# Will this change to a Trainium2 kernel pass its check?

The kernel runs 3 model parts in a row (tinystar, lstm, stablelm) on the 8 cores of one Trainium2 chip. It is written with Tile and Bass and kept as a source tree under src/, which a build step joins into one file. The check builds it, runs it in the instruction-level simulator with the race detector on, and compares the outputs with a reference. The source before the change passes.

## The change

~~~diff
--- a/src/duet.py
+++ b/src/duet.py
@@ -44,8 +44,8 @@
         return piece
     def stored(self, *tensors):
         return lambda s: s.hold(s.dve, s.stated + 1, *tensors)
-    def own_inputs(self, i):
-        return lambda s: project.own_columns(s, self.c, self.ls, s.dve, i)
+    def own_inputs(self, s):
+        project.own_columns(s, self.c, self.ls, s.dve)
     def own_rows(self, *steps):
         def piece(s):
             for i, n in enumerate(steps):
@@ -83,25 +83,25 @@
     def turned_mix(self, half):
         return lambda s: self.decode.turn(s, half)
     def ahead(self):
-        return {0: {FORGET: (self.warm(3),)}, 2: {FORGET: (self.own_rows(1),), IN: (self.first_rows(1),)}, 5: {FORGET: (self.weigh(1),)},
+        return {0: {FORGET: (self.warm(6),)}, 2: {FORGET: (self.own_rows(1),), IN: (self.first_rows(1),)}, 5: {FORGET: (self.weigh(1),)},
                 7: {FORGET: (self.taken(1),), CELL: (self.total(0), self.total(1)), OUT: (self.turned_mix(0), self.turned_mix(1))}}
     def turned(self, s):
         heads.turned(s, self.arena, self.c, self.sl)
     def pieces(self):
         low, high, y0, y1 = (0, 1), (2, 3), list(self.outputs.y0.values()), self.outputs.y1
         return (
-            (self.second_drive, self.pump(2), self.drive(1, low), self.warm(2), self.turn(9)),
-            (self.own_inputs(0), self.pump(2), self.drive(1, high), self.own_rows(0), self.first_rows(0), self.drive(2, low), self.decode.prepare,
+            (self.second_drive, self.pump(2), self.drive(1, low), self.turn(6)),
+            (self.drive(1, high), self.own_inputs, self.pump(2), self.drive(2, low), self.own_rows(0), self.first_rows(0), self.warm(3, 7), self.decode.prepare,
              self.turn(3)),
-            (self.pump(3), self.drive(2, high), self.drive(3, low + high), self.warm(4, 7), self.own_inputs(1), self.fold(1), self.own_inputs(2)),
+            (self.pump(3), self.drive(2, high), self.drive(3, low + high), self.warm(4, 7), self.turn(3)),
             (self.pump(2), self.turned, self.fold(2), self.qkv(0), self.qkv(1), self.rotate, self.stored(y0[0])),
             (self.own_columns, self.pump(2), self.queries, self.scores(0), self.pump(1), self.rows(0), self.new_scores, self.scores(1), self.weigh(0),
-             self.rows(1)),
+             self.rows(1), self.stored(y0[1])),
             (self.pump(2), self.scores(2), self.scores(3), self.rows(2), self.spread(0), self.rows(3), self.weigh(2), self.qkv(2), self.mixed(0), self.weigh(3),
-             self.spread(1), self.stored(y0[1])),
+             self.spread(1), self.stored(y0[2])),
             (self.pump(3), self.mixed(1), self.spread(2), self.own_rows(3), self.spread(3), self.mixed(2), self.taken(0), self.decode.new_share, self.mixed(3),
-             self.stored(y0[2])),
-            (self.own_rows(2, 4, 5, 6), self.stored(y0[3], y1[0])),
+             self.stored(y0[3])),
+            (self.own_rows(2, 4, 5, 6), self.stored(y1[0])),
         )
     def sends(self):
         ls, sl, out = self.ls, self.sl, self.outputs
@@ -110,19 +110,18 @@
         mixes = [lambda h=h: self.exchange.gather(sl.mixall[h][:].rearrange("p r u b -> p r (u b)"), sl.mixt[h][:].rearrange("p u b -> p (u b)"))
                  for h in range(2)]
         ahead = {2: [lambda: self.exchange.gather(sl.x[:], ls.first[:])], 7: mixes}
-        behind = ([lambda: start.send_inputs(ls, self.exchange, 2)], first(0), [], first(1) + store(0), first(2, 0), first(3) + store(1), store(2),
-                  store(3) + [lambda: out.store_rows(0, act=True)])
+        behind = (first(0), first(1), [], first(2) + store(0), first(3, 0) + store(1), store(2), store(3), [lambda: out.store_rows(0, act=True)])
         return [(ahead.get(n, []), b) for n, b in enumerate(behind)]
     def run(self, outputs):
         self.outputs = outputs
         lanes, arena, c, ls, sl, ahead = self.lanes, self.arena, self.c, self.ls, self.sl, self.ahead()
-        for i in range(2):
-            start.send_inputs(ls, self.exchange, i)
+        start.send_inputs(ls, self.exchange)
         with Section(lanes, "start_state") as s:
             start.start_state(s, arena, c, ls)
             for n in (1, 2):
                 heads.shift(s, arena, c, sl, n, 1 + n)
             c.table(s, Act.Exp)
+            heads.fold(s, sl, 1)
         for n, (pieces, sends) in enumerate(zip(self.pieces(), self.sends())):
             steps.run(lanes, arena, c, ls, n, self.stream, self.exchange, pieces, sends, ahead.get(n, {}))
             if n == 2:
--- a/src/lstm/cell.py
+++ b/src/lstm/cell.py
@@ -1,5 +1,5 @@
 from src.common.types import P, Act, Alu
-from src.lstm.config import CELL, FORGET, FT, IN, KT, OUT, SEQS, sent
+from src.lstm.config import CELL, FORGET, FT, IN, KT, OUT, SEQS
 PAIR = (0, 1, 0, 2)
 ORDER = (FORGET, IN, CELL, OUT)
 def gate(arena, i, t, q):
@@ -21,7 +21,7 @@
                 last = nc.tensor.matmul(out, lhsT=p.w_in[:, k, q * P:(q + 1) * P], rhs=p.inputs(2 * i + t, k), start=i > 0 and q == IN and k == 0,
                                         stop=False, skip_group_check=True)
     s.pe.mark(last)
-    s.done(s.pe, p.w_in, *(p.xt[sent(2 * i + t)[0]] for t in steps), arena.pairs[PAIR[i]])
+    s.done(s.pe, p.w_in, *(p.xt[min(2 * i + t, 1)] for t in steps), arena.pairs[PAIR[i]])
 def back(s, arena, p, i, t, q, state):
     for k in range(KT):
         last = s.lanes.nc.tensor.matmul(gate(arena, i, t, q), lhsT=p.w_back[:, k, q * P:(q + 1) * P], rhs=state[:, k, :],
--- a/src/lstm/config.py
+++ b/src/lstm/config.py
@@ -3,10 +3,5 @@
 FT = 6
 FIRST_I, PER = 32, 12
 IN, FORGET, CELL, OUT = range(4)
-AHEAD = (2, 2, 4)
-def sent(n):
-    i = 0
-    while n >= AHEAD[i]:
-        n, i = n - AHEAD[i], i + 1
-    return i, n
+AHEAD = (1, STEPS - 1)
 
--- a/src/lstm/plan.py
+++ b/src/lstm/plan.py
@@ -1,10 +1,10 @@
 from src.common.types import BF16, F32, P
 from src.common.norm import STATS
-from src.lstm.config import AHEAD, FT, HID, KT, PER, SEQS, STEPS, sent
+from src.lstm.config import AHEAD, FT, HID, KT, PER, SEQS, STEPS
 class Plan:
     def inputs(self, n, k):
-        i, at = sent(n)
-        return self.xt[i][:].rearrange("p r (n f b) -> p n f r b", f=FT, b=PER)[:, at, k]
+        src = self.xt[0] if n == 0 else self.xt[1]
+        return src[:].rearrange("p r (n f b) -> p n f r b", f=FT, b=PER)[:, max(n - 1, 0), k]
     def __init__(self, arena):
         early = arena.region("act", skip=3072)
         self.xt = [early.take(f"ls_xt{i}", [P, 8, n * FT * PER], BF16) for i, n in enumerate(AHEAD)]
@@ -12,11 +12,7 @@
         self.state = [act.take(f"ls_state{i}", [P, KT, SEQS], BF16) for i in range(STEPS)]
         h0t = act.at
         self.h0t = act.take("ls_h0t", [P, KT, SEQS], BF16)
-        at = h0t
-        self.xown = []
-        for i, n in enumerate(AHEAD):
-            self.xown.append(arena.place(f"ls_xown{i}", [P, n, SEQS], BF16, at))
-            at += n * SEQS * 2
+        self.xown = arena.place("ls_xown", [P, STEPS, SEQS], BF16, h0t)
         act = arena.region("act", skip=36 * 1024)
         self.send = [act.take(f"ls_send{i}", [P, SEQS], BF16) for i in range(2)]
         self.cell = [act.take(f"ls_cell{i}", [P, SEQS], F32) for i in range(2)]
--- a/src/lstm/project.py
+++ b/src/lstm/project.py
@@ -2,31 +2,27 @@
 from src.common import moves
 from src.common.norm import beside, features
 from src.common.types import P
-from src.lstm.config import FT, KT, PER, SEQS, sent
+from src.lstm.config import AHEAD, FT, KT, PER, SEQS
 FIRST = (slice(0, SEQS), slice(SEQS, P))
-def own_columns(s, c, p, lane, i):
+def own_columns(s, c, p, lane):
     copy = s.lanes.nc.scalar.copy if lane is s.act else s.lanes.nc.vector.tensor_copy
-    src = p.xt[i][:].rearrange("p r (n f b) -> p n f r b", f=FT, b=PER)[:, :, bass.ds(c.pid % FT, 1)]
-    out = p.xown[i][:].rearrange("p n (f r b) -> p n f r b", f=1, r=8)
-    lane.mark(copy(out, src))
-    s.give(p.xown[i].name, lane)
-    s.hand(lane, p.xown[i])
-    s.done(lane, p.xt[i])
-    if i == 0:
-        lane.mark(copy(p.natural[:].rearrange("p (b r) -> p r b", r=8), c.ident[0:SEQS, 0:SEQS].rearrange("p (r b) -> p r b", r=8)))
-        s.give(p.natural.name, lane)
-        s.hand(lane, p.natural)
-        s.done(lane, c.ident)
+    for i, n in enumerate(AHEAD):
+        src = p.xt[i][:].rearrange("p r (n f b) -> p n f r b", f=FT, b=PER)[:, :, bass.ds(c.pid % FT, 1)]
+        out = p.xown[:, i:i + n, :].rearrange("p n (f r b) -> p n f r b", f=1, r=8)
+        lane.mark(copy(out, src))
+    lane.mark(copy(p.natural[:].rearrange("p (b r) -> p r b", r=8), c.ident[0:SEQS, 0:SEQS].rearrange("p (r b) -> p r b", r=8)))
+    s.give(p.xown.name, lane)
+    s.hand(lane, p.xown, p.natural)
+    s.done(lane, c.ident, *p.xt)
 def rows(s, arena, c, p, n, bank, lane):
     nc, (y1, t) = s.lanes.nc, p.rows(n)
     ps = arena.bank(bank)[0:SEQS, 0:P]
-    i, at = sent(n)
-    s.claim(s.pe, bank, p.xown[i].name)
+    s.claim(s.pe, bank, p.xown.name)
     for k in range(KT):
         nc.tensor.matmul(ps, lhsT=p.state[n][:, k, :], rhs=p.w_own[:, k, :], start=k == 0, stop=False)
-    nc.tensor.matmul(ps, lhsT=p.xown[i][:, at, :], rhs=c.ident[:], start=False, stop=False)
+    nc.tensor.matmul(ps, lhsT=p.xown[:, n, :], rhs=c.ident[:], start=False, stop=False)
     k = s.pe.mark(nc.tensor.matmul(ps, lhsT=c.ones[:, 0:SEQS], rhs=p.b_out[:], start=False, stop=True))
-    s.done(s.pe, p.w_own, p.state[n], p.xown[i], p.b_out, c.ident, c.ones, arena.pairs[bank // 2])
+    s.done(s.pe, p.w_own, p.state[n], p.xown, p.b_out, c.ident, c.ones, arena.pairs[bank // 2])
     k = moves.copy_after(s, lane, y1[:, t, :], ps, (s.pe, k))
     s.give(bank, lane, k)
     s.give(("rows", n), lane, k)
@@ -35,7 +31,7 @@
 def first_rows(s, arena, p, n, bank):
     nc, part = s.lanes.nc, FIRST[n]
     ps = arena.bank(bank)[part, 0:P]
-    s.claim(s.pe, bank, ("rows", n), p.natural.name)
+    s.claim(s.pe, bank, ("rows", n))
     n = s.pe.mark(nc.tensor.matmul(ps, lhsT=p.natural[:, 0:part.stop - part.start], rhs=p.y1[0][:, n, :], start=True, stop=True))
     out = p.first[part, :]
     s.give(bank, s.dve, moves.copy_after(s, s.dve, features(out), ps, (s.pe, n)))
--- a/src/lstm/start.py
+++ b/src/lstm/start.py
@@ -15,9 +15,11 @@
     for lane, _ in ready:
         s.done(lane, p.y0)
     s.done(s.pe, p.y0, c.ident, arena.pairs[3])
-def send_inputs(p, exchange, i):
-    first, n = sum(AHEAD[:i]), AHEAD[i]
-    exchange.gather(p.xt[i][:], p.xsend[:, first:first + n].rearrange("p n f b -> p (n f b)"))
+def send_inputs(p, exchange):
+    first = 0
+    for xt, n in zip(p.xt, AHEAD):
+        exchange.gather(xt[:], p.xsend[:, first:first + n].rearrange("p n f b -> p (n f b)"))
+        first += n
 def start_state(s, arena, c, p):
     nc = s.lanes.nc
     ps = arena.bank16(4)
--- a/src/lstm/steps.py
+++ b/src/lstm/steps.py
@@ -26,7 +26,7 @@
             piece(s)
     for send in sends[0]:
         send()
-    exchange.gather(p.state[n][:], p.send[t][:], hold=n == 0)
+    exchange.gather(p.state[n][:], p.send[t][:])
     for send in sends[1]:
         send()
 
--- a/src/schedule.py
+++ b/src/schedule.py
@@ -6,7 +6,7 @@
 from src.duet import Duet, Early
 from src.outputs import TOKENS, Outputs
 from src.lstm import load as lstm_load
-from src.lstm.config import AHEAD, STEPS
+from src.lstm.config import STEPS
 from src.lstm.plan import Plan as LstmPlan
 from src.stablelm import load as stablelm_load
 from src.stablelm.keys import Keys
@@ -14,7 +14,7 @@
 from src.tinystar import layers as tinystar
 from src.tinystar import load as tinystar_load
 from src.tinystar.plan import Plan as TinystarPlan
-SENDS = 2 + 2 * 2 + len(AHEAD) + STEPS + len(TOKENS) + 1 + STEPS // 2 + 1 + 2 + 2 + 1
+SENDS = 2 + 2 * 2 + 2 + STEPS + len(TOKENS) + 1 + STEPS // 2 + 1 + 2 + 2 + 1
 DMAS = RING + 5
 def all_loads(ins, c, ts, ls, sl):
     first, second = tinystar_load.loads(ins, ts, 0), tinystar_load.loads(ins, ts, 1)
~~~

## Review

The change merges three input gathers into two, drops hold, moves pieces between steps and turns xown into one tile. What does src/duet.py do in each piece?

~~~text
$ cat -n src/duet.py | sed -n '1,80p'
1	from src.common import norm
2	from src.common.order import Section
3	from src.common.types import Act
4	from src.common.warm import warm
5	from src.lstm import cell, project, start, steps
6	from src.lstm.config import CELL, FORGET, IN, OUT
7	from src.stablelm import attend, heads, load, output
8	class Early:
9	    def __init__(self, lanes, arena, c, ls, sl, keys, ins, vectors):
10	        self.arena, self.c, self.ls, self.sl, self.keys, self.ins, self.lane = arena, c, ls, sl, keys, ins, vectors
11	    def vectors(self, s):
12	        load.small(s, self.ins, self.sl, self.lane)
13	    def columns(self, s):
14	        load.columns(s, self.arena, self.c, self.sl, 4)
15	    def hidden(self, s):
16	        self.keys.turn(s, 20)
17	    def wait(self, s):
18	        heads.shift(s, self.arena, self.c, self.sl, 0, 4)
19	        heads.fold(s, self.sl, 0)
20	    def hand_over(self, s, ready):
21	        start.turned(s, self.arena, self.c, self.ls, ready)
22	class Duet:
23	    def __init__(self, lanes, arena, c, ls, sl, keys, stream, exchange):
24	        self.lanes, self.arena, self.c, self.ls, self.sl, self.stream, self.exchange = lanes, arena, c, ls, sl, stream, exchange
25	        self.keys, self.decode, self.own = keys, attend.Decode(lanes.nc, arena, c, sl), lanes.dma()
26	    def turn(self, n):
27	        return lambda s: self.keys.turn(s, n)
28	    def pump(self, n, behind=False):
29	        def piece(s):
30	            if behind:
31	                s.sp.wait(s.dve, s.dve.n)
32	            self.stream.pump(s, n, 2)
33	        return piece
34	    def drive(self, i, quarters, step=(0, 1)):
35	        return lambda s: cell.drive(s, self.arena, self.ls, i, quarters, step)
36	    def second_drive(self, s):
37	        self.drive(0, range(4), (1,))(s)
38	    def fold(self, n):
39	        return lambda s: heads.fold(s, self.sl, n)
40	    def warm(self, n, bank=5):
41	        def piece(s):
42	            warm(s, self.arena, bank, self.c.ident[:], self.ls.w_back[:, 0, :], n)
43	            s.done(s.pe, self.c.ident)
44	        return piece
45	    def stored(self, *tensors):
46	        return lambda s: s.hold(s.dve, s.stated + 1, *tensors)
47	    def own_inputs(self, i):
48	        return lambda s: project.own_columns(s, self.c, self.ls, s.dve, i)
49	    def own_rows(self, *steps):
50	        def piece(s):
51	            for i, n in enumerate(steps):
52	                project.rows(s, self.arena, self.c, self.ls, n, 7 - i % 2, s.dve if i % 2 else s.act)
53	        return piece
54	    def first_rows(self, n):
55	        return lambda s: project.first_rows(s, self.arena, self.ls, n, 6)
56	    def own_columns(self, s):
57	        load.own_input(s, self.c, self.sl, self.own)
58	    def qkv(self, part):
59	        return lambda s: heads.project(s, self.arena, self.c, self.sl, part)
60	    def rotate(self, s):
61	        heads.rotate(s, self.sl)
62	    def queries(self, s):
63	        heads.spread(s, self.arena, self.c, self.sl, self.decode)
64	    def new_scores(self, s):
65	        heads.new_scores(s, self.arena, self.sl)
66	    def scores(self, g):
67	        return lambda s: self.decode.scores(s, g)
68	    def rows(self, *groups):
69	        return lambda s: self.decode.rows(s, *groups)
70	    def weigh(self, g):
71	        return lambda s: self.decode.weigh(s, g)
72	    def spread(self, g):
73	        return lambda s: self.decode.spread(s, g)
74	    def mixed(self, g):
75	        return lambda s: self.decode.mix(s, g)
76	    def taken(self, half):
77	        def piece(s):
78	            self.decode.take(s, 2 * half)
79	            self.decode.take(s, 2 * half + 1)
80	        return piece
~~~

Lines 1-80 of src/duet.py show the wrappers. What does each step of src/lstm/steps.py do around the gather, and what stands for hold there?

~~~text
$ cat -n src/lstm/steps.py | sed -n '1,40p'
1	from src.common.order import Section
2	from src.lstm import cell
3	def run(lanes, arena, c, p, n, stream, exchange, pieces, sends, ahead):
4	    i, t = divmod(n, 2)
5	    with Section(lanes, f"step{n}") as s:
6	        s.early(s.pe, arena.pairs[cell.PAIR[i]])
7	        s.early(s.act, p.gate, p.prod, arena.pairs[cell.PAIR[i]])
8	        s.early(s.dve, p.gate, p.prod, *p.cell, p.send[t])
9	        state = p.state[n - 1] if n else p.h0t
10	        if n == 0:
11	            for q in cell.ORDER:
12	                cell.back(s, arena, p, 0, 0, q, state)
13	        def add(q):
14	            for piece in ahead.get(q, ()):
15	                piece(s)
16	            if n == 0:
17	                cell.drive(s, arena, p, 0, (q,), (0,))
18	                return s.pe.n
19	            return s.pe.mark(cell.back(s, arena, p, i, t, q, state))
20	        cell.advance(s, arena, p, i, t, add)
21	        s.give(p.w_back.name, s.pe)
22	        s.done(s.pe, p.w_back, state, arena.pairs[cell.PAIR[i]])
23	        s.stated = s.dve.n - 1
24	        stream.behind(s, s.dve, s.stated)
25	        for piece in pieces:
26	            piece(s)
27	    for send in sends[0]:
28	        send()
29	    exchange.gather(p.state[n][:], p.send[t][:], hold=n == 0)
30	    for send in sends[1]:
31	        send()
~~~

src/lstm/steps.py line 29 passes hold for step 0 alone. Where does src/lstm/plan.py place xt, state, h0t, xown, natural, send and the rows?

~~~text
$ cat -n src/lstm/plan.py | sed -n '1,60p'
1	from src.common.types import BF16, F32, P
2	from src.common.norm import STATS
3	from src.lstm.config import AHEAD, FT, HID, KT, PER, SEQS, STEPS, sent
4	class Plan:
5	    def inputs(self, n, k):
6	        i, at = sent(n)
7	        return self.xt[i][:].rearrange("p r (n f b) -> p n f r b", f=FT, b=PER)[:, at, k]
8	    def __init__(self, arena):
9	        early = arena.region("act", skip=3072)
10	        self.xt = [early.take(f"ls_xt{i}", [P, 8, n * FT * PER], BF16) for i, n in enumerate(AHEAD)]
11	        act = arena.region("act", skip=12 * 1024)
12	        self.state = [act.take(f"ls_state{i}", [P, KT, SEQS], BF16) for i in range(STEPS)]
13	        h0t = act.at
14	        self.h0t = act.take("ls_h0t", [P, KT, SEQS], BF16)
15	        at = h0t
16	        self.xown = []
17	        for i, n in enumerate(AHEAD):
18	            self.xown.append(arena.place(f"ls_xown{i}", [P, n, SEQS], BF16, at))
19	            at += n * SEQS * 2
20	        act = arena.region("act", skip=36 * 1024)
21	        self.send = [act.take(f"ls_send{i}", [P, SEQS], BF16) for i in range(2)]
22	        self.cell = [act.take(f"ls_cell{i}", [P, SEQS], F32) for i in range(2)]
23	        self.gate = act.take("ls_gate", [P, 4, SEQS], F32)
24	        self.prod = act.take("ls_prod", [P, 2, SEQS], F32)
25	        self.xsend = act.take("ls_xsend", [P, STEPS, FT, PER], BF16)
26	        self.y1 = [act.take(f"ls_y1{i}", [SEQS, 2, P], BF16) for i in range(3)] + [act.take(f"ls_y13{i}", [SEQS, 1, P], BF16) for i in range(2)]
27	        self.y0 = arena.region("act", skip=46080).take("y0", [P, FT * P], BF16)
28	        const = arena.region("const", skip=11 * 1024)
29	        self.w_own = const.take("ls_w_own", [P, KT, P], BF16)
30	        self.b_out = const.take("ls_b_out", [P, P], BF16)
31	        self.b_in = const.take("ls_b_in", [4, P], BF16)
32	        self.b_gate = const.take("ls_b_gate", [P, 4], F32)
33	        self.natural = const.take("ls_natural", [SEQS, SEQS], BF16)
34	        raw = arena.region("raw")
35	        self.w_in = raw.take("ls_w_in", [P, KT, 4 * P], BF16)
36	        self.w_back = raw.take("ls_w_back", [P, KT, 4 * P], BF16)
37	        keys = arena.region("keys", skip=60 * 1024 + P)
38	        self.h0 = [keys.take(f"ls_h0{i}", [SEQS, HID // 2], BF16) for i in range(2)]
39	        late = arena.region("ring", skip=62 * 1024)
40	        self.c0 = late.take("ls_c0", [SEQS, P], BF16)
41	        self.first = late.take("ls_first", [P, P // 2 + STATS], F32)
42	    def rows(self, n):
43	        return (self.y1[n // 2], n % 2) if n < STEPS - 2 else (self.y1[n - 3], 0)
~~~

src/lstm/steps.py line 29 calls exchange.gather with hold. Where are gather, hold, SENDS, AHEAD and last_trigger defined and used in src/?

~~~text
$ grep -rnE 'def gather|hold|SENDS|AHEAD|last_trigger|sent\(|xown|\.natural|send_inputs' src
src/duet.py:46:        return lambda s: s.hold(s.dve, s.stated + 1, *tensors)
src/duet.py:113:        behind = ([lambda: start.send_inputs(ls, self.exchange, 2)], first(0), [], first(1) + store(0), first(2, 0), first(3) + store(1), store(2),
src/duet.py:120:            start.send_inputs(ls, self.exchange, i)
src/duet.py:131:                norm.power(lanes, c, sl, self.exchange.cc.last_trigger)
src/schedule.py:9:from src.lstm.config import AHEAD, STEPS
src/schedule.py:17:SENDS = 2 + 2 * 2 + len(AHEAD) + STEPS + len(TOKENS) + 1 + STEPS // 2 + 1 + 2 + 2 + 1
src/schedule.py:48:    with Exchange(tc, SENDS, buffers) as exchange:
src/common/order.py:50:    def hold(self, lane, n, *tensors):
src/common/exchange.py:17:    def gather(self, every, mine, pattern="R p f -> S p R f", hold=False):
src/common/exchange.py:21:        self.cc.wait_inc(sem, inc, acquire=[every], block_collective=hold)
src/lstm/config.py:6:AHEAD = (2, 2, 4)
src/lstm/config.py:7:def sent(n):
src/lstm/config.py:9:    while n >= AHEAD[i]:
src/lstm/config.py:10:        n, i = n - AHEAD[i], i + 1
src/lstm/start.py:4:from src.lstm.config import AHEAD, FIRST_I, KT, PER, SEQS
src/lstm/start.py:18:def send_inputs(p, exchange, i):
src/lstm/start.py:19:    first, n = sum(AHEAD[:i]), AHEAD[i]
src/lstm/project.py:10:    out = p.xown[i][:].rearrange("p n (f r b) -> p n f r b", f=1, r=8)
src/lstm/project.py:12:    s.give(p.xown[i].name, lane)
src/lstm/project.py:13:    s.hand(lane, p.xown[i])
src/lstm/project.py:16:        lane.mark(copy(p.natural[:].rearrange("p (b r) -> p r b", r=8), c.ident[0:SEQS, 0:SEQS].rearrange("p (r b) -> p r b", r=8)))
src/lstm/project.py:17:        s.give(p.natural.name, lane)
src/lstm/project.py:18:        s.hand(lane, p.natural)
src/lstm/project.py:23:    i, at = sent(n)
src/lstm/project.py:24:    s.claim(s.pe, bank, p.xown[i].name)
src/lstm/project.py:27:    nc.tensor.matmul(ps, lhsT=p.xown[i][:, at, :], rhs=c.ident[:], start=False, stop=False)
src/lstm/project.py:29:    s.done(s.pe, p.w_own, p.state[n], p.xown[i], p.b_out, c.ident, c.ones, arena.pairs[bank // 2])
src/lstm/project.py:38:    s.claim(s.pe, bank, ("rows", n), p.natural.name)
src/lstm/project.py:39:    n = s.pe.mark(nc.tensor.matmul(ps, lhsT=p.natural[:, 0:part.stop - part.start], rhs=p.y1[0][:, n, :], start=True, stop=True))
src/lstm/project.py:45:    s.done(s.pe, p.natural, arena.pairs[bank // 2])
src/lstm/cell.py:24:    s.done(s.pe, p.w_in, *(p.xt[sent(2 * i + t)[0]] for t in steps), arena.pairs[PAIR[i]])
src/lstm/plan.py:3:from src.lstm.config import AHEAD, FT, HID, KT, PER, SEQS, STEPS, sent
src/lstm/plan.py:6:        i, at = sent(n)
src/lstm/plan.py:10:        self.xt = [early.take(f"ls_xt{i}", [P, 8, n * FT * PER], BF16) for i, n in enumerate(AHEAD)]
src/lstm/plan.py:16:        self.xown = []
src/lstm/plan.py:17:        for i, n in enumerate(AHEAD):
src/lstm/plan.py:18:            self.xown.append(arena.place(f"ls_xown{i}", [P, n, SEQS], BF16, at))
src/lstm/plan.py:33:        self.natural = const.take("ls_natural", [SEQS, SEQS], BF16)
src/lstm/steps.py:29:    exchange.gather(p.state[n][:], p.send[t][:], hold=n == 0)
src/stablelm/output.py:14:        s.dve.mark(nc.vector.tensor_tensor(p.y2[half][rows, :], p.xown[rows, :], ps, Alu.add))
(43 lines in all)
~~~

The grep shows src/common/exchange.py line 21 turning hold into block_collective on wait_inc, and src/lstm/plan.py places xown over ls_h0t. How does the exchange choose semaphores and counts, and what does it order for each gather?

~~~text
$ cat -n src/common/exchange.py | sed -n '1,60p'
1	from concourse import mybir
2	from concourse.replica_groups import get_cc_xor_peer_info
3	from src.common.types import CORES, GROUPS
4	NODE = 128
5	class Exchange:
6	    def __init__(self, tc, sems, buffers):
7	        self.tc, self.used = tc, 0
8	        self.open = tc.collective(replica_groups=GROUPS, shared_outs=buffers, sems=sems)
9	    def __enter__(self):
10	        self.cc = self.open.__enter__()
11	        self.own = self.cc.sems[-1]
12	        return self
13	    def __exit__(self, *args):
14	        if args[0] is None:
15	            assert self.used + 1 == len(self.cc.sems), f"{self.used} sends"
16	        return self.open.__exit__(*args)
17	    def gather(self, every, mine, pattern="R p f -> S p R f", hold=False):
18	        sem = self.cc.sems[self.used]
19	        self.used += 1
20	        inc = self.cc.remote_dma_broadcast_einops(every, mine, remote_sem=sem, repeat=pattern)
21	        self.cc.wait_inc(sem, inc, acquire=[every], block_collective=hold)
22	    def to_peer(self, other, mine):
23	        sem = self.cc.sems[self.used]
24	        self.used += 1
25	        for arm in self.tc.SwitchCoreId([mybir.EngineType.Pool], n=NODE):
26	            peer = get_cc_xor_peer_info(arm.logical, 2)
27	            self.cc.remote_dma(other, mine, remote_sem=sem, pid=peer.peer_pid, routing_id=peer.peer_routing_id, dma_engine_mask=peer.peer_dma_mask)
28	        self.cc.wait_inc(sem, get_cc_xor_peer_info(0, 2).peer_dma_mask.bit_count(), acquire=[other])
29	    def to_first(self, *sends, kept=(), settle=None):
30	        sends = (*kept, *sends)
31	        sems = self.cc.sems[self.used:self.used + len(sends)]
32	        self.used += len(sends)
33	        peers = [get_cc_xor_peer_info(r, r) for r in range(CORES)]
34	        for arm in self.tc.SwitchCoreId([mybir.EngineType.Pool], n=NODE):
35	            r = arm.logical % CORES
36	            peer = get_cc_xor_peer_info(arm.logical, r)
37	            for sem, (every, mine, slot, cores) in zip(sems, sends):
38	                if r in cores:
39	                    own = self.own if any(mine is other[1] for other in kept) else None
40	                    self.cc.remote_dma(slot(r), mine, remote_sem=sem, pid=peer.peer_pid, routing_id=peer.peer_routing_id,
41	                                       dma_engine_mask=peer.peer_dma_mask, local_sem=own)
42	                if r == 0:
43	                    self.cc.wait_inc(sem, sum(peers[q].peer_dma_mask.bit_count() for q in cores), acquire=[every])
44	            if settle is not None:
45	                self.cc.wait_inc(self.own, peer.peer_dma_mask.bit_count(), acquire_for_writing=[settle], block_collective=True)
~~~

Hazard one: the merged xown tile is live from step 1. The grep pointed to hold at line 50 of src/common/order.py. How do early, give, claim, hand, done and hold build waits between engines and tile releases?

~~~text
$ cat -n src/common/order.py | sed -n '1,80p'
1	class Lane:
2	    def __init__(self, engine, sem):
3	        self.engine, self.sem, self.n, self.seen = engine, sem, 0, {}
4	    def mark(self, inst, by=1):
5	        inst.then_inc(self.sem, by)
6	        self.n += by
7	        return self.n
8	    def wait(self, other, n):
9	        if n > self.seen.get(other, 0):
10	            self.engine.wait_ge(other.sem, n)
11	            self.seen[other] = n
12	    def wait_self(self):
13	        self.wait(self, self.n)
14	class Lanes:
15	    def __init__(self, tc, dmas):
16	        nc = tc.nc
17	        self.tc, self.nc = tc, nc
18	        self.spare = [tc.alloc_semaphore(f"dma{i}") for i in range(dmas)]
19	        self.pe = Lane(nc.tensor, tc.alloc_semaphore("lane_pe"))
20	        self.act = Lane(nc.scalar, tc.alloc_semaphore("lane_act"))
21	        self.dve = Lane(nc.vector, tc.alloc_semaphore("lane_dve"))
22	        self.pool = Lane(nc.gpsimd, tc.alloc_semaphore("lane_pool"))
23	        self.sp = Lane(nc.sync, None)
24	        self.dmas = []
25	    def dma(self):
26	        lane = Lane(None, self.spare.pop(0))
27	        self.dmas.append(lane)
28	        return lane
29	class Section:
30	    def __init__(self, lanes, name):
31	        self.lanes, self.name, self.keys, self.credits, self.arrivals = lanes, name, {}, {}, {}
32	        self.ends, self.hands, self.banks, self.started = {}, [], {}, []
33	        self.pe, self.act, self.dve, self.pool, self.sp = lanes.pe, lanes.act, lanes.dve, lanes.pool, lanes.sp
34	    def _all(self):
35	        return [self.pe, self.act, self.dve, self.pool, self.sp, *self.lanes.dmas]
36	    def __enter__(self):
37	        for lane in self._all():
38	            lane.n, lane.seen = 0, {}
39	        self.guard = self.lanes.tc.tile_critical(name=self.name, done=self.keys)
40	        self.guard.__enter__()
41	        return self
42	    def done(self, lane, *tensors):
43	        self.banks.update({(lane, t.name): (lane.n, t) for t in tensors if t.name.startswith("banks")})
44	        self.ends.setdefault(lane, {}).update((t.name, t) for t in tensors if not t.name.startswith("banks"))
45	    def hand(self, lane, *tensors, skip=0):
46	        self.hands.append((lane, lane.n + skip, tensors))
47	    def alone(self, c, lane, *tensors):
48	        self.hand(lane, *tensors)
49	        lane.mark(lane.engine.copy(c.spark[:], c.minus_half[:]) if lane is self.act else lane.engine.engine_nop())
50	    def hold(self, lane, n, *tensors):
51	        self.hands.append((lane, n, tensors))
52	        self.early(self.sp, *tensors)
53	    def early(self, lane, *tensors):
54	        lane.engine.clobber_nop([lane.engine.lower_ap(t[:]) for t in tensors])
55	    def give(self, what, lane, n=None):
56	        self.credits.setdefault(what, []).append((lane, lane.n if n is None else n))
57	    def claim(self, lane, *what):
58	        for one in what:
59	            for other, n in self.credits.pop(one, ()):
60	                lane.wait(other, n)
61	    def arrived(self, lane, tensor):
62	        for dma, n in self.arrivals.get(tensor.name, ()):
63	            lane.wait(dma, n)
64	    def load(self, lane, out, in_, *tensors, engine=None, run=None):
65	        cap = {"max_dma_last_dim": run} if run else {}
66	        n = lane.mark((engine or self.lanes.nc.sync).dma_start(out=out, in_=in_, **cap), 16)
67	        if tensors:
68	            self.done(lane, *tensors)
69	        return n
70	    def __exit__(self, *args):
71	        if args[0] is None:
72	            for (lane, _), (n, bank) in self.banks.items():
73	                self.keys.setdefault((lane.sem, n), []).append(bank[:])
74	            for lane, n, tensors in self.hands:
75	                self.keys.setdefault((lane.sem, min(n, lane.n)), []).extend(t[:] for t in tensors)
76	            for lane in self._all():
77	                if lane.n:
78	                    self.keys.setdefault((lane.sem, lane.n), []).extend(t[:] for t in self.ends.get(lane, {}).values())
79	        return self.guard.__exit__(*args)
~~~

SENDS at line 17 of src/schedule.py loses len(AHEAD) for a literal 2. What uses SENDS, and in which order are the phases, loads and exchange set there?

~~~text
$ cat -n src/schedule.py | sed -n '1,80p'
1	from src.common.arena import Arena
2	from src.common.consts import Consts
3	from src.common.exchange import Exchange
4	from src.common.order import Lanes
5	from src.common.stream import RING, Stream
6	from src.duet import Duet, Early
7	from src.outputs import TOKENS, Outputs
8	from src.lstm import load as lstm_load
9	from src.lstm.config import AHEAD, STEPS
10	from src.lstm.plan import Plan as LstmPlan
11	from src.stablelm import load as stablelm_load
12	from src.stablelm.keys import Keys
13	from src.stablelm.plan import Plan as StablelmPlan
14	from src.tinystar import layers as tinystar
15	from src.tinystar import load as tinystar_load
16	from src.tinystar.plan import Plan as TinystarPlan
17	SENDS = 2 + 2 * 2 + len(AHEAD) + STEPS + len(TOKENS) + 1 + STEPS // 2 + 1 + 2 + 2 + 1
18	DMAS = RING + 5
19	def all_loads(ins, c, ts, ls, sl):
20	    first, second = tinystar_load.loads(ins, ts, 0), tinystar_load.loads(ins, ts, 1)
21	    keys = stablelm_load.cache(sl.raw, ins["stablelm_k_past"])
22	    values = stablelm_load.cache(sl.values, ins["stablelm_v_past"])
23	    w_q, w_k, w_v, w_o = stablelm_load.weights(ins, sl)
24	    slots = ts.slots.tensors
25	    for i, load in enumerate(values[12:]):
26	        load.over(sl.keys[i])
27	    for i, slot in ((0, 1), (2, 2), (4, 3), (6, 4)):
28	        for load in values[i:i + 2]:
29	            load.over(slots[slot])
30	    w_back, w_in, h0a, h0b, c0, b_in, b_out, w_own = lstm_load.loads(ins, c, ls)
31	    for slot, loads in ((0, w_q), (5, w_k), (6, (c0, *w_v))):
32	        for load in loads:
33	            load.over(slots[slot])
34	    return [*first, *second[:3], w_back, w_in, h0a, h0b, b_in, b_out, w_own, *second[3:], c0, *w_k, *keys[:12], *w_q, *keys[12:15], *w_v,
35	            *values[:2], keys[15], *values[2:], *w_o]
36	def run(tc, ins, outs):
37	    nc = tc.nc
38	    arena, lanes = Arena(nc), Lanes(tc, DMAS)
39	    ts, ls, sl = TinystarPlan(arena), LstmPlan(arena), StablelmPlan(arena)
40	    stream = Stream(lanes)
41	    def first(s, c):
42	        tinystar_load.first(s, ins, c, ts, lanes.dma())
43	    c = Consts(lanes, arena, first, (*ts.rows, ls.b_out, sl.bias))
44	    outputs = Outputs(nc, outs, c.pid)
45	    stream.add(all_loads(ins, c, ts, ls, sl))
46	    keys, vectors = Keys(sl), [lanes.dma() for _ in range(2)]
47	    buffers = [*(t[:] for t in (*ts.kvall, *ts.htx, ts.partx, *ls.xt, *ls.state, sl.x, *sl.mixall, *sl.y2all)), *outputs.buffers()]
48	    with Exchange(tc, SENDS, buffers) as exchange:
49	        tinystar.run(lanes, arena, c, ts, stream, exchange, ins, vectors, ls.y0, Early(lanes, arena, c, ls, sl, keys, ins, vectors[1]))
50	        Duet(lanes, arena, c, ls, sl, keys, stream, exchange).run(outputs)
~~~

src/common/exchange.py line 21 uses block_collective. Which files of the library define wait_inc, block_collective and last_trigger?

~~~text
$ grep -rnE 'block_collective|def wait_inc|last_trigger' lib/concourse
(library or docs, not printed)
~~~

Hazard two: a send whose ordering rested on that hold. The grep pointed to lib/concourse/tile.py lines 727-806. What does wait_inc order with and without block_collective?

~~~text
$ cat -n lib/concourse/tile.py | sed -n '736,815p'
(library or docs, not printed)
~~~

All gathers share one collective opened before tinystar. Hazard three: remote writes into act bytes 7680-12288 now come earlier. The tinystar tiles may share the act region with xt. Where does the tinystar plan place them?

~~~text
$ cat -n src/tinystar/plan.py | sed -n '1,75p'
1	from src.common.stream import Slots
2	from src.common.types import BF16, F32, P
3	from src.tinystar.config import B_Q, D, E, G_M, GROUPS, JT, KT, LAYERS, UT, VECTORS
4	class Plan:
5	    def __init__(self, arena):
6	        act = arena.region("act")
7	        self.x = [act.take(f"ts_x{name}", [P, D], BF16) for name in ("h", "l")]
8	        self.kvall = [act.take("ts_kvall0", [P, 8, P], BF16)]
9	        wkv = [act.at]
10	        self.wkv = [act.take("ts_wkv0", [P, KT, P], BF16)]
11	        act = arena.region("act", skip=12 * 1024)
12	        self.kvall.append(act.take("ts_kvall1", [P, 8, P], BF16))
13	        wkv.append(act.at)
14	        self.wkv.append(act.take("ts_wkv1", [P, KT, P], BF16))
15	        self.xn = act.take("ts_xn", [P, D], BF16)
16	        self.ht = act.take("ts_ht", [P, KT, P], BF16)
17	        self.qt = act.take("ts_qt", [P, GROUPS, 512], BF16)
18	        self.kt = act.take("ts_kt", [P, JT, P], BF16)
19	        self.kv = act.take("ts_kv", [P, P], BF16)
20	        self.vrow = act.take("ts_vrow", [P, JT, P], BF16)
21	        self.vt = act.take("ts_vt", [P, JT, E + 2], BF16)
22	        self.st = act.take("ts_st", [P, 2, 6], F32)
23	        self.mv = act.take("ts_mv", [P, 2], F32)
24	        self.rstd = act.take("ts_rstd", [P, 1], F32)
25	        self.top = act.take("ts_top", [P, 12], BF16)
26	        pt = act.at
27	        self.pt = [act.take(f"ts_pt{i}", [P, 512], BF16) for i in range(4)]
28	        self.htx = [arena.place(f"ts_htx{l}", [P, KT, P], BF16, at) for l, at in enumerate(wkv)]
29	        self.part, self.partx = (arena.place(f"ts_{name}", [P, D], BF16, pt + at) for name, at in (("part", 0), ("partx", 2048)))
30	        self.inv = act.take("ts_inv", [P, 4], F32)
31	        self.quotient = act.take("ts_quotient", [P, 4, E], BF16)
32	        self.mix = act.take("ts_mix", [P, KT, P], BF16)
33	        self.x32 = act.take("ts_x32", [P, D], F32)
34	        self.hid = act.take("ts_hid", [P, 2, UT, P], BF16)
35	        self.tokens = arena.region("act", skip=37 * 1024).take("ts_tokens", [P, D], BF16)
36	        const = arena.region("const", skip=2048)
37	        self.mask = const.take("ts_mask", [P, 2 * P], BF16)
38	        late = arena.region("act", skip=43904)
39	        assert act.at <= late.at
40	        self.maskt = late.take("ts_maskt", [P, 2, P], BF16)
41	        self.rows = [const.take(f"ts_rows{l}", [P, 2 * D], BF16) for l in range(LAYERS)]
42	        self.vrows = [const.take(f"ts_vrows{l}", [VECTORS - B_Q, P], BF16) for l in range(LAYERS)]
43	        self.vec16 = [const.take(f"ts_vec16{l}", [P, G_M], BF16) for l in range(LAYERS)]
44	        self.other16 = [const.take(f"ts_other16{l}", [P, B_Q - G_M], BF16) for l in range(LAYERS)]
45	        self.vec = [const.take(f"ts_vec{l}", [P, VECTORS], F32) for l in range(LAYERS)]
46	        ring = arena.region("ring")
47	        self.slots = Slots([ring.take(f"ts_w{i}", [P, 6, D], BF16) for i in range(7)])
~~~

src/tinystar/plan.py places tiles in the act region from its start, the lstm plan from 3072 on; xt still ends at 12288. Hazard four: claims in first_rows and rows. Which PE waits stand on banks and natural, and which lanes do they name?

~~~text
$ cat -n src/lstm/project.py | sed -n '1,50p'
1	import concourse.bass as bass
2	from src.common import moves
3	from src.common.norm import beside, features
4	from src.common.types import P
5	from src.lstm.config import FT, KT, PER, SEQS, sent
6	FIRST = (slice(0, SEQS), slice(SEQS, P))
7	def own_columns(s, c, p, lane, i):
8	    copy = s.lanes.nc.scalar.copy if lane is s.act else s.lanes.nc.vector.tensor_copy
9	    src = p.xt[i][:].rearrange("p r (n f b) -> p n f r b", f=FT, b=PER)[:, :, bass.ds(c.pid % FT, 1)]
10	    out = p.xown[i][:].rearrange("p n (f r b) -> p n f r b", f=1, r=8)
11	    lane.mark(copy(out, src))
12	    s.give(p.xown[i].name, lane)
13	    s.hand(lane, p.xown[i])
14	    s.done(lane, p.xt[i])
15	    if i == 0:
16	        lane.mark(copy(p.natural[:].rearrange("p (b r) -> p r b", r=8), c.ident[0:SEQS, 0:SEQS].rearrange("p (r b) -> p r b", r=8)))
17	        s.give(p.natural.name, lane)
18	        s.hand(lane, p.natural)
19	        s.done(lane, c.ident)
20	def rows(s, arena, c, p, n, bank, lane):
21	    nc, (y1, t) = s.lanes.nc, p.rows(n)
22	    ps = arena.bank(bank)[0:SEQS, 0:P]
23	    i, at = sent(n)
24	    s.claim(s.pe, bank, p.xown[i].name)
25	    for k in range(KT):
26	        nc.tensor.matmul(ps, lhsT=p.state[n][:, k, :], rhs=p.w_own[:, k, :], start=k == 0, stop=False)
27	    nc.tensor.matmul(ps, lhsT=p.xown[i][:, at, :], rhs=c.ident[:], start=False, stop=False)
28	    k = s.pe.mark(nc.tensor.matmul(ps, lhsT=c.ones[:, 0:SEQS], rhs=p.b_out[:], start=False, stop=True))
29	    s.done(s.pe, p.w_own, p.state[n], p.xown[i], p.b_out, c.ident, c.ones, arena.pairs[bank // 2])
30	    k = moves.copy_after(s, lane, y1[:, t, :], ps, (s.pe, k))
31	    s.give(bank, lane, k)
32	    s.give(("rows", n), lane, k)
33	    s.hand(lane, y1)
34	    s.done(lane, arena.pairs[bank // 2])
35	def first_rows(s, arena, p, n, bank):
36	    nc, part = s.lanes.nc, FIRST[n]
37	    ps = arena.bank(bank)[part, 0:P]
38	    s.claim(s.pe, bank, ("rows", n), p.natural.name)
39	    n = s.pe.mark(nc.tensor.matmul(ps, lhsT=p.natural[:, 0:part.stop - part.start], rhs=p.y1[0][:, n, :], start=True, stop=True))
40	    out = p.first[part, :]
41	    s.give(bank, s.dve, moves.copy_after(s, s.dve, features(out), ps, (s.pe, n)))
42	    s.dve.wait_self()
43	    s.dve.mark(nc.vector.bn_stats(beside(out), features(out)))
44	    s.hand(s.pe, p.y1[0])
45	    s.done(s.pe, p.natural, arena.pairs[bank // 2])
46	    s.hand(s.dve, p.first)
47	    s.done(s.dve, arena.pairs[bank // 2])
~~~

Lines 24-47 show rows claiming the bank and xown; the new give at lane.n follows the natural copy, so the PE wait on xown covers natural. Hazard five: warm(3, 7) now follows own_rows(0), whose copy reads bank 7 on ACT. Does warm claim the bank before its matmuls?

~~~text
$ cat -n src/common/warm.py | sed -n '1,30p'
1	def warm(s, arena, bank, lhs, rhs, n):
2	    s.claim(s.pe, bank, ("gates", bank // 2))
3	    for _ in range(n):
4	        last = s.lanes.nc.tensor.matmul(arena.bank(bank), lhsT=lhs, rhs=rhs, start=True, stop=True)
5	    if n:
6	        s.pe.mark(last)
7	        s.done(s.pe, arena.pairs[bank // 2])
~~~

Warm claims bank 7, and keys.turn adds up: 20+9+3=32 before, 20+6+3+3=32 now. A limit on 144- or 1008-byte rows stays open. The remaining question is whether the changed kernel builds, stays free of races and matches the reference.

## Verdict

1. The change merges the xt gathers into 1+7 steps, merges xown, drops the hold of step 0, and moves sends, fold(1), warm and turn pieces.
2. Memory: xt still ends at 12288 (3072+1152+8064). The third gather was behind the hold; act bytes 6656-12288 hold no tinystar tile, since ts_wkv0 ends at 3072+2048+1536=6656. xown fills 24576-26112, as ls_h0t does; step0 marks h0t done on PE before the write.
3. Counts: each gather takes its own semaphore; SENDS and the gathers both fall by one. The hold made Pool wait before this collective's later sends; acquire still orders the readers of state0.
4. Natural: own_columns gives xown at lane.n after the natural copy, and rows(0) claims it on PE before first_rows(0), so the dropped claim is covered.
5. Bank 7: warm claims it, so PE waits for the ACT copy of rows(0).
6. Turns stay at 20+6+3+3=32.
7. Open: no read line rules out a limit on 144- and 1008-byte rows or on unheld sends, and decode.prepare was not read.

Forecast: passes.

## The check

~~~text
tile_stack_tinystar_lstm_stablelm.py: 35 modules, 1823 lines
Relative error of output 0 in the simulator: 4.566e-03
Relative error of output 1 in the simulator: 4.889e-03
Relative error of output 2 in the simulator: 6.002e-03
1 passed
~~~

## What the pass rests on

The check passed, with errors of 4.566e-03, 4.889e-03 and 6.002e-03. With the claim on natural gone, one PE wait on the xown credit stands for both tiles in step1. Does the kernel fail when that wait alone is removed?

In src/lstm/project.py own_columns gives xown at the DVE count behind the copies into ls_xown and ls_natural. The claim of p.xown.name in rows makes PE wait for that count in step1. The changed first_rows no longer claims natural, so this one wait guards both tiles. In the lines read, PE waits in step1 otherwise for ACT, whose waits on DVE lie before own_inputs. Without the claim the PE matmuls that read ls_xown and ls_natural have no order behind the DVE copies, a data race inside one section, which Tile does not repair.

~~~diff
--- a/src/lstm/project.py
+++ b/src/lstm/project.py
@@ -17,7 +17,7 @@
 def rows(s, arena, c, p, n, bank, lane):
     nc, (y1, t) = s.lanes.nc, p.rows(n)
     ps = arena.bank(bank)[0:SEQS, 0:P]
-    s.claim(s.pe, bank, p.xown.name)
+    s.claim(s.pe, bank)
     for k in range(KT):
         nc.tensor.matmul(ps, lhsT=p.state[n][:, k, :], rhs=p.w_own[:, k, :], start=k == 0, stop=False)
     nc.tensor.matmul(ps, lhsT=p.xown[:, n, :], rhs=c.ident[:], start=False, stop=False)
~~~

The build likely succeeds and the race detector likely stops the run with a RaceCondition between a DVE copy into ls_xown or ls_natural and a PE matmul that reads it in step1.

~~~text
tile_stack_tinystar_lstm_stablelm.py: 35 modules, 1823 lines
E   concourse.bass_interp.WorkerRaceCondition: Worker process crashed during simulation: 1 (exit code 1), 2 (exit code 1), 3 (exit code 1), 4 (exit code 1), 5 (exit code 1), 6 (exit code 1), 7 (exit code 1), 8 (exit code 1)
E   Worker 1 raised bass_rust.RaceCondition: Single-core race (core 0)
E   READ(timed_kernel/ls_xown_155) without proper synchronization with prior op WRITE(timed_kernel/ls_xown_155) which is DVE instruction #210, but this READ is only synchronized with DVE instructions through #196.
E   Prior Instruction I-3303 : DVE TensorCopy wait:S[DMAHOSTGEN3_88]>=32 out=[dt.bfloat16@timed_kernel/ls_xown_155_set:[[768, 128], [1, 96]]] in=[dt.bfloat16@timed_kernel/ls_xt0_144_set:R[DVE_tmp_10331][[576, 128], [72, 8], [1, 12]]]  update:S[lane_dve]++1 layer=timed_kernel
E   Current Instruction I-3341 :  PE Matmult out=[dt.float32@banks67_set+512:[[1024, 96], [1, 128]]] in=[dt.bfloat16@timed_kernel/ident_272_set:[[128, 128], [1, 128]], dt.bfloat16@timed_kernel/ls_xown_155_set:[[768, 128], [1, 96]]] start_tensor_calc=False stop_tensor_calc=False tile_size=(128, 128) tile_position=(0, 0)  layer=timed_kernel
E   Prior WRITE AP: PhysicalAccessPattern(ap=[[768, 128], [1, 96]], offset=0, dtype=dt.bfloat16, dynamic_ap_info=None, memref='timed_kernel/ls_xown_155', memsetref='timed_kernel/ls_xown_155_set', shape_register=None, bass_ap=None)
E   Current READ AP: PhysicalAccessPattern(ap=[[768, 128], [1, 96]], offset=0, dtype=dt.bfloat16, dynamic_ap_info=None, memref='timed_kernel/ls_xown_155', memsetref='timed_kernel/ls_xown_155_set', shape_register=None, bass_ap=None)
E   Shadow view of prior WRITE:1090
E   Shadow view of current READ:1090
E   Prior Instruction Traceback:
E     File "test_sim_stack_tinystar_lstm_stablelm.py", line 1161, in test_tile_stack_tinystar_lstm_stablelm
E       _rtest()
E     File "test_sim_stack_tinystar_lstm_stablelm.py", line 867, in test_tile_stack_tinystar_lstm_stablelm
E       _ret = tile_stack_tinystar_lstm_stablelm_kernel(tc, ins, outs)
E     File "src/main.py:10, in tile_stack_tinystar_lstm_stablelm_kernel
E       schedule__run(tc, ins, outs)
E     File "src/schedule.py:50, in schedule__run
E       duet__Duet(lanes, arena, c, ls, sl, keys, stream, exchange).run(outputs)
E     File "src/duet.py:126, in run
E       lstm_steps__run(lanes, arena, c, ls, n, self.stream, self.exchange, pieces, sends, ahead.get(n, {}))
E     File "src/lstm/steps.py:26, in lstm_steps__run
E       piece(s)
E     File "src/duet.py:48, in own_inputs
E       lstm_project__own_columns(s, self.c, self.ls, s.dve)
E     File "src/lstm/project.py:12, in lstm_project__own_columns
E       lane.mark(copy(out, src))
E   Current Instruction Traceback:
E     File "test_sim_stack_tinystar_lstm_stablelm.py", line 1161, in test_tile_stack_tinystar_lstm_stablelm
E       _rtest()
E     File "test_sim_stack_tinystar_lstm_stablelm.py", line 867, in test_tile_stack_tinystar_lstm_stablelm
E       _ret = tile_stack_tinystar_lstm_stablelm_kernel(tc, ins, outs)
E     File "src/main.py:10, in tile_stack_tinystar_lstm_stablelm_kernel
E       schedule__run(tc, ins, outs)
E     File "src/schedule.py:50, in schedule__run
E       duet__Duet(lanes, arena, c, ls, sl, keys, stream, exchange).run(outputs)
E     File "src/duet.py:126, in run
E       lstm_steps__run(lanes, arena, c, ls, n, self.stream, self.exchange, pieces, sends, ahead.get(n, {}))
E     File "src/lstm/steps.py:26, in lstm_steps__run
E       piece(s)
E     File "src/duet.py:52, in piece
...
E     File "src/lstm/project.py:23, in lstm_project__rows
E       nc.tensor.matmul(ps, lhsT=p.xown[:, n, :], rhs=c.ident[:], start=False, stop=False)
E   caused by RuntimeError: in instruction I-3341: OpDebugInfo(OpDebugInfoData { op_name: None, tensorizer_id: None, filename: Some("tile_stack_tinystar_lstm_stablelm.py"), lineno: Some(420), bass_funcname: Some("lstm_project__rows"), kernel_name: Some("test_tile_stack_tinystar_lstm_stablelm:timed_kernel"), 
E   (The other workers' errors are in this exception's `raised`, and on stderr.)
1 failed
~~~

## Why

In src/lstm/project.py, the changed own_columns copies into ls_xown and ls_natural on DVE, then gives the xown credit at the DVE count behind these copies. In step 1, rows claims that credit, so PE waits on lane_dve before its matmul reads ls_xown, and first_rows follows on PE without its own claim on natural. With only the xown claim removed, RaceCondition named the DVE write of ls_xown, instruction #210, and a PE read synchronized only through #196. That run does not isolate ls_natural, the dropped hold, the earlier sends, the moved fold(1) or the gather split; the passing run covers them only together. To carry away: in step 1 the kernel held where rows claimed the credit given behind the DVE copy of its input columns, and the changed kernel raced on ls_xown without that claim.

Read before the verdict: src/duet.py:1-80, src/lstm/steps.py:1-40, src/lstm/plan.py:1-60, src/common/exchange.py:1-60, src/common/order.py:1-80, src/schedule.py:1-80, lib/concourse/tile.py:736-815, src/tinystar/plan.py:1-75, src/lstm/project.py:1-50, src/common/warm.py:1-30.
